# Will this change to a Trainium2 kernel pass its check?

The kernel runs 3 model parts in a row (dinov, qwen, clip) on the 8 cores of one Trainium2 chip. It is written with Tile and Bass and kept as a source tree under src/, which a build step joins into one file. The check builds it, runs it in the instruction-level simulator with the race detector on, and compares the outputs with a reference. The source before the change passes.

## The change

~~~diff
--- a/src/qwen/qkv.py
+++ b/src/qwen/qkv.py
@@ -2,7 +2,7 @@
 from src.common.names import ALU, BF16, F32, P
 from src.qwen.config import CT, E, HQ, KT, PT
 WAIT_KV = 7000
-FIRST_KV = (5000, 9500)
+FIRST_KV = (8000, 9500)
 def kv_slots(k, ch):
     span = slice(ch * CT + PT, (ch + 1) * CT)
     return [k.kT[:, span], k.vT[:, span]]
--- a/src/qwen/stages.py
+++ b/src/qwen/stages.py
@@ -32,7 +32,10 @@
     if l == 0:
         yield from residual(k, ch)
     k.drv.spawn(queries(k, l, ch), rank=0 if l == ch == 0 else 1)
-    if l == 0 and ch:
+    if l == ch == 0:
+        yield Need("qT", 0, 0, 1)
+        start.masks(k)
+    elif l == 0:
         yield Need("settled")
     yield from attention(k, l, ch)
     yield from project(k, l, ch)
--- a/src/qwen/start.py
+++ b/src/qwen/start.py
@@ -80,7 +80,6 @@
     yield 200, 0
     gain_columns(k)
     yield 100, 0
-    masks(k)
 def count_up(k):
     k.steps = k.tile("sq", [RP, 2, CORES, OT], F32, "steps")
     k.nc.gpsimd.iota(
~~~

## Review

The diff moves start.masks(k) out of a start generator into the layer-0 chain of src/qwen/stages.py, and raises the first value of FIRST_KV to 8000. Which tiles does masks write in src/qwen/start.py, on which engines, and what runs around the removed call?

~~~text
$ cat -n src/qwen/start.py | sed -n '1,80p'
1	import numpy as np
2	from src.common.matmul import copy_out, spread, turns
3	from src.common.names import ALU, BF16, CORES, ENG, F32, P
4	from src.common.softmax import paired, write_mask
5	from src.common.topology import arms
6	from src.common.vectors import Vectors, as_rows
7	from src.qwen.config import CHUNKS, CT, D, E, HQ, KT, LAYERS, NEG, OT, PT, RP, RT, T
8	def position_table():
9	    table = np.zeros((CORES, RP, RT + CORES), np.float32)
10	    for c in range(CORES):
11	        table[c, :, :RT] = paired(RT * RP, OT, c).reshape(RT, RP).T
12	        table[c, :, RT:] = [OT * (c ^ b) for b in range(CORES)]
13	    return table
14	def alloc(k):
15	    k.vec = Vectors(k.tile("prows", [P, P], BF16))
16	    k.vec.cols = k.tile("prm", [P, 2 * LAYERS * KT], F32)
17	    k.gpk = k.tile("gpk", [P, KT], BF16)
18	    k.brow = k.tile("brow", [P, (HQ + 2) * E], BF16)
19	    k.rope = k.tile("rope", [P, CHUNKS, 2, PT], BF16)
20	    k.mask = k.tile("mask", [RP, 1 + RT, CT], BF16)
21	    k.kT = k.tile("kT", [P, T], BF16)
22	    k.vT = k.tile("vT", [P, T], BF16)
23	    k.v = k.tile("v", [P, T // P, E], BF16)
24	    k.cs = k.tile("cs", [PT, CHUNKS, 4, E // 2], BF16)
25	    k.pos = k.tile("pos", [RP, RT + CORES], F32)
26	    k.xin = [k.tile(f"xin{ch}", [PT, D], BF16) for ch in range(CHUNKS)]
27	    k.x = [k.tile(f"x{ch}", [P, KT, OT], F32) for ch in range(CHUNKS)]
28	def token_rows(k):
29	    halves = [(ch, i) for ch in range(CHUNKS) for i in range(2)]
30	    return lambda rank: [(ch * CT + (rank ^ i) * OT, k.xin[ch][i * OT:(i + 1) * OT, :]) for ch, i in halves]
31	def load_small(k):
32	    small = k.stream.small
33	    small(k.gpk[:], k.ins["g_a"][0].rearrange("(p k) -> p k", k=KT))
34	    cos, sin = (k.ins[name].rearrange("(h t) d -> t h d", h=CHUNKS) for name in ("cos", "sin"))
35	    pos = k.nc.inline_tensor(position_table(), name="positions")
36	    for core in arms(k.tc, ENG.SP):
37	        for i in range(2):
38	            here, there = slice(i * OT, (i + 1) * OT), slice((core.rank ^ i) * OT, ((core.rank ^ i) + 1) * OT)
39	            small(k.cs[here, :, 0, :], cos[there, :, :])
40	            small(k.cs[here, :, 2, :], sin[there, :, :])
41	        small(k.pos[:], pos[core.rank])
42	def load_vectors(k):
43	    at = 0
44	    for name in ("b_k", "b_v", "b_q"):
45	        row = k.ins[name][0:1, :]
46	        k.stream.small(k.brow[0:1, at:at + row.shape[1]], row)
47	        at += row.shape[1]
48	    for name in ("g_a", "g_m", "b_q", "b_k", "b_v"):
49	        k.vec.load(k.stream, name, as_rows(k.ins[name]))
50	def zero_fills(k):
51	    nc = k.nc
52	    nc.vector.memset(k.brow[:], 0.0)
53	    nc.vector.memset(k.vec.rows[64:, :], 0.0)
54	    nc.vector.memset(k.mask[:, 0, :], 0.0)
55	    nc.vector.memset(k.v[:], 0.0)
56	def ahead(k):
57	    alloc(k)
58	    load_small(k)
59	    zero_fills(k)
60	    count_up(k)
61	    load_vectors(k)
62	def gain_columns(k):
63	    gains = 2 * LAYERS * KT
64	    ps = k.room("ps_prm", BF16, 0, 0)
65	    k.vec.turn(k.nc, ps, k.ident, gains)
66	    copy_out(k.nc.vector, k.vec.cols[:], ps[:, :gains])
67	def rope_tables(k):
68	    nc, half = k.nc, E // 2
69	    both = k.cs[:].rearrange("p c (i j) e -> p c i j e", i=2)
70	    copy_out(nc.vector, both[:, :, :, 1], both[:, :, :, 0])
71	    ps = k.room("ps_rope", BF16, 0, 0)
72	    view = ps[:, :2 * CHUNKS * PT].rearrange("p (c i t) -> p c i t", c=CHUNKS, i=2)
73	    src = lambda ch, i: k.cs[:, ch, 2 * i:2 * i + 2, :].rearrange("p a e -> p (a e)")
74	    turns(nc, k.ident, [(view[:, ch, i], src(ch, i)) for ch in range(CHUNKS) for i in range(2)])
75	    copy_out(nc.vector, k.rope[:, :, 0], view[:, :, 0])
76	    copy_out(nc.vector, k.rope[:half, :, 1], view[:half, :, 1])
77	    nc.vector.tensor_scalar_mul(k.rope[half:, :, 1], view[half:, :, 1], -1.0)
78	def tables(k):
79	    rope_tables(k)
80	    yield 200, 0
~~~

These lines show mask row block 0 zeroed by vector and k.pos loaded through k.stream.small, but not masks itself, which lies past line 80. Which tiles does masks read and write, and does anything follow the removed call in tables?

~~~text
$ cat -n src/qwen/start.py | sed -n '78,130p'
78	def tables(k):
79	    rope_tables(k)
80	    yield 200, 0
81	    gain_columns(k)
82	    yield 100, 0
83	    masks(k)
84	def count_up(k):
85	    k.steps = k.tile("sq", [RP, 2, CORES, OT], F32, "steps")
86	    k.nc.gpsimd.iota(
87	        k.steps[:, 0], pattern=[[0, CORES], [1, OT]], base=0, channel_multiplier=0, allow_small_or_imprecise_dtypes=True
88	    )
89	def masks(k):
90	    nc, keys = k.nc, k.steps[:, 1]
91	    nc.vector.tensor_tensor(out=keys, in0=k.steps[:, 0], in1=spread(k.pos[:, RT:], 2, OT), op=ALU.add)
92	    for r in range(RT):
93	        write_mask(nc, k.mask[:, 1 + r, :], keys.rearrange("p b t -> p (b t)"), k.pos[:, r:r + 1], NEG)
~~~

The lines show masks reading k.steps[:, 0] and writing k.steps[:, 1] on vector, and k.steps is made in count_up under the first name sq; nothing follows the removed call in tables. Who else takes sq or steps across src/?

~~~text
$ grep -rnE '"sq"|steps|def tile|def room|masks|\.mask\b|tables\(|FIRST_KV|"settled"|"qT"' src
src/qwen/stages.py:36:        yield Need("settled")
src/qwen/stages.py:44:    steps = [(l, ch) for l in range(LAYERS) for ch in range(CHUNKS)]
src/qwen/stages.py:45:    for i, (l, ch) in enumerate(steps):
src/qwen/stages.py:53:        solo = i + 1 == len(steps)
src/qwen/stages.py:62:            yield Need("h2", *steps[i + 1])
src/qwen/stages.py:63:            link(chain_landing(k, l + 1, ch, pair=True) + y_landing(k, *steps[i + 1]))
src/qwen/stages.py:66:            yield Need("h2", *steps[i + 1])
src/qwen/stages.py:67:            k.outbound.open(y_landing(k, *steps[i + 1]) + k.more)
src/qwen/stages.py:77:    yield Need("settled")
src/qwen/stages.py:107:    k.drv.post("settled")
src/qwen/stages.py:118:        k.drv.spawn(start.tables(k), rank=0)
src/qwen/norm.py:27:    sq = k.tile("sq", [PT, D], BF16)
src/qwen/config.py:27:        for name in ("h1", "qT", "mix", "h2", "hid", "h1in", "h2in", "orecv", "yin", "split"):
src/qwen/config.py:37:    def room(self, name, dtype, l, ch):
src/qwen/start.py:20:    k.mask = k.tile("mask", [RP, 1 + RT, CT], BF16)
src/qwen/start.py:54:    nc.vector.memset(k.mask[:, 0, :], 0.0)
src/qwen/start.py:67:def rope_tables(k):
src/qwen/start.py:78:def tables(k):
src/qwen/start.py:79:    rope_tables(k)
src/qwen/start.py:83:    masks(k)
src/qwen/start.py:85:    k.steps = k.tile("sq", [RP, 2, CORES, OT], F32, "steps")
src/qwen/start.py:87:        k.steps[:, 0], pattern=[[0, CORES], [1, OT]], base=0, channel_multiplier=0, allow_small_or_imprecise_dtypes=True
src/qwen/start.py:89:def masks(k):
src/qwen/start.py:90:    nc, keys = k.nc, k.steps[:, 1]
src/qwen/start.py:91:    nc.vector.tensor_tensor(out=keys, in0=k.steps[:, 0], in1=spread(k.pos[:, RT:], 2, OT), op=ALU.add)
src/qwen/start.py:93:        write_mask(nc, k.mask[:, 1 + r, :], keys.rearrange("p b t -> p (b t)"), k.pos[:, r:r + 1], NEG)
src/qwen/attention.py:33:        mask = k.mask[:, 0:r + 2:r + 1, :] if n > 1 else k.mask[:, 1 + r:2 + r, :]
src/qwen/attention.py:72:    yield Need("qT", l, ch, 0)
src/qwen/attention.py:80:        yield Need("qT", l, ch, 1)
src/qwen/attention.py:96:        yield Need("qT", l, ch, 1)
src/qwen/ffn.py:14:def tile_cols(k, l, which, m):
src/qwen/qkv.py:5:FIRST_KV = (5000, 9500)
src/qwen/qkv.py:42:    k.drv.post("kv", l, ch, wait=WAIT_KV if l else FIRST_KV[ch])
src/qwen/qkv.py:45:    qT = k.tile("qT", [P, HQ, PT], BF16, f"qT{l}_{ch}")
src/qwen/qkv.py:62:        k.drv.post("qT", l, ch, part, wait=120 + 1800)
src/main.py:8:def tile_stack_dinov_qwen_clip_kernel(tc, ins, outs):
src/common/sync.py:43:def relay(tc, name, made, taken, steps, reads, writes):
src/common/sync.py:46:        for make, _, _ in steps:
src/common/sync.py:48:        for i, (_, engine, take) in enumerate(steps):
src/common/driver.py:23:def pieces(steps, at_once=1):
(51 lines in all)
~~~

The grep shows that src/qwen/norm.py:27 also takes sq, and that k.steps is held there until masks. Who uses the norm's sq, on which engines, and does its call come before masks?

~~~text
$ cat -n src/qwen/norm.py | sed -n '1,60p'
1	from types import SimpleNamespace
2	from src.common.layer import EPS
3	from src.common.matmul import copy_out, spread, sums, turns
4	from src.common.names import ACTF, ALU, BF16, F32, P
5	from src.common.norm import column_sums, powers, rsqrt_by_pow, times
6	from src.qwen.config import D, E, HQ, KT, OT, PT
7	WAIT_H1 = 6500
8	def rstd_by_table(k, name, total, n):
9	    r = k.tile("rstd", [total.shape[0], n], F32, name)[:]
10	    powers(k.nc, [(r, -0.5)], total, r, k.eps[:total.shape[0], 0:1], scale=1.0 / D)
11	    return r
12	def rstd_by_pow(k, name, total):
13	    nc = k.nc
14	    r = k.tile("rcol", [OT, 2], F32, name)
15	    nc.vector.tensor_scalar(out=r[:, 0:1], in0=total, scalar1=1.0 / D, scalar2=EPS, op0=ALU.mult, op1=ALU.add)
16	    rsqrt_by_pow(nc, r[:, 1:2], r[:, 0:1], k.consts.minus_half[0:OT])
17	    dg = k.tile("rdiag", [OT, OT], F32, name + "_d")
18	    nc.vector.tensor_scalar_mul(dg[:], k.ident_f[:OT, :OT], r[:, 1:2])
19	    yield 0, 1500
20	    ps = k.room(name + "_b", F32, 1, 0)
21	    sums(nc, ps[:, :OT], [(k.ones_f[:OT], dg[:])])
22	    yield 100, 300
23	    return ps[:, :OT]
24	def first_norm(k, l, ch):
25	    nc = k.nc
26	    xin = k.xin[ch]
27	    sq = k.tile("sq", [PT, D], BF16)
28	    r = k.tile("r0", [PT, 4], F32, f"r0_{ch}")
29	    nc.scalar.activation(out=sq[:], in_=xin[:], func=ACTF.Square, accum_out=r[:, 0:1])
30	    powers(nc, [(r[:, 2:3], -0.5), (r[:, 3:4], 0.5)], r[:, 0:1], r[:, 1:2], k.eps[:PT], scale=1.0 / D)
31	    xps = k.room(f"ps_x{ch}", BF16, 0, 0)
32	    k.stream.passed(("x", ch), turns(nc, k.ident, [(xps[:, j * PT:(j + 1) * PT], xin[:, j:D:KT]) for j in range(KT)]))
33	    view = xps[:, :KT * PT].rearrange("p (k t) -> p k t", t=PT)
34	    h1 = k.tile("h1", [P, KT, PT], BF16, f"h1_0_{ch}")
35	    for ks in (slice(0, 6), slice(6, 12)):
36	        times(nc, h1[:, ks], view[:, ks], gain=k.gpk[:, ks])
37	    yield 1000, 300
38	    tables = k.tile("tab", [P, 3, PT], F32, f"tab{ch}")
39	    inv = k.tile("inv", [P, PT], BF16, f"inv{ch}")
40	    def finish():
41	        ps = k.room(f"ps_r{ch}", F32, 0, 0)
42	        for i in (1, 0):
43	            column = r[:, 2 + i:3 + i].to_broadcast([PT, P])
44	            sums(nc, ps[:, i * PT:(i + 1) * PT], [(column, k.ident_f[0:PT, 0:PT])])
45	        copy_out(nc.scalar, inv[:], ps[:, PT:2 * PT])
46	        copy_out(nc.scalar, tables[:, 2], ps[:, :PT])
47	        times(nc, tables[:, :2], k.rope[:, ch], row=ps[:, :PT])
48	    order = ["k", "v"] + [f"q{h}" for h in range(HQ)]
49	    bias = {name: (k.brow[:, i * E:(i + 1) * E], inv[:]) for i, name in enumerate(order)}
50	    k.h1[ch] = SimpleNamespace(at=lambda j: h1[:, j, :], rstd=tables[:, 2], tables=tables, bias=bias, finish=finish)
51	def residual(k, ch):
52	    ps = k.room(f"ps_res{ch}", BF16, 0, 0)
53	    turns(k.nc, k.ident, [(ps[:, j * OT:(j + 1) * OT], k.xin[ch][:OT, j * P:(j + 1) * P]) for j in range(KT)])
54	    copy_out(k.nc.scalar, k.x[ch][:].rearrange("p k t -> p (k t)"), ps[:, :KT * OT])
55	    yield 400, 0
56	def rstd_of(k, x, name, by_table):
57	    nc = k.nc
58	    sq, _ = k.source("osend", [P, KT, OT], name + "_sq")
59	    nc.scalar.activation(out=sq[:], in_=x[:], func=ACTF.Square)
60	    yield 0, 800
~~~

The first grep placed the edited chain and the spawn of start.tables in src/qwen/stages.py. In which order are norm, residual, queries, tables and attention spawned or run for layer 0 and chunks 0 and 1?

~~~text
$ cat -n src/qwen/stages.py | sed -n '1,80p'
1	from src.common.driver import Need, PeDriver, after
2	from src.common.exchange import Block
3	from src.common.matmul import warm
4	from src.common.names import BF16, CORES, ENG, P
5	from src.common.rows import Handover
6	from src.common.sync import follow
7	from src.qwen import loads, start
8	from src.qwen.attention import attention, project
9	from src.qwen.config import CHUNKS, KT, LAYERS, OT, Qwen
10	from src.qwen.ffn import BESIDE, down, finals, gate_up, solo_gate_up, y_landing
11	from src.qwen.norm import ffn_input, first_norm, later_norm, residual
12	from src.qwen.qkv import keys_values, kv_slots, queries
13	H2_WAIT = 1000
14	READS = 8
15	LAST_ROWS_WAIT = 5000
16	ROWS_WAIT = 3800
17	def chain_landing(k, l, ch, pair):
18	    n = k.split[ch] = 2 if l == ch == 0 else 1
19	    k.orecv[ch] = k.tile("orecv", [P, KT, OT], BF16, f"orecv{l}_{ch}")
20	    k.h2in[ch] = k.tile("h2all", [P, n, CORES, KT // n, OT], BF16, f"h2all{l}_{ch}")
21	    outs = [*kv_slots(k, ch), k.orecv[ch][:], *(k.h2in[ch][:, i] for i in range(n))]
22	    if pair:
23	        k.exchange.release(("h1", ch))
24	        k.h1in[ch] = k.tile("h1", [P, 2, KT, OT], BF16, f"h1_{l}_{ch}")
25	        outs.append(k.h1in[ch][:, 1])
26	    return Block(outs, 2 + n + pair, reads=READS)
27	def chain(k, l, ch):
28	    yield from (later_norm if l else first_norm)(k, l, ch)
29	    if l == 0 and ch:
30	        yield Need("alone")
31	    yield from keys_values(k, l, ch)
32	    if l == 0:
33	        yield from residual(k, ch)
34	    k.drv.spawn(queries(k, l, ch), rank=0 if l == ch == 0 else 1)
35	    if l == 0 and ch:
36	        yield Need("settled")
37	    yield from attention(k, l, ch)
38	    yield from project(k, l, ch)
39	    yield from ffn_input(k, l, ch, by_table=l == 0 and ch == 0)
40	    k.drv.post("sent", l, ch)
41	    k.drv.post("h2", l, ch, wait=H2_WAIT if l == ch == 0 else 6000)
42	def main(k):
43	    drv, link = k.drv, k.exchange.open
44	    steps = [(l, ch) for l in range(LAYERS) for ch in range(CHUNKS)]
45	    for i, (l, ch) in enumerate(steps):
46	        yield Need("h2", l, ch)
47	        if i == 0:
48	            yield Need("alone")
49	            k.early = False
50	            k.nc.scalar.preload_act_table_set("exp_and_others")
51	            drv.spawn(forward(k), rank=8, wait=3000)
52	        k.exchange.settle()
53	        solo = i + 1 == len(steps)
54	        yield from (solo_gate_up if solo else gate_up)(k, l, ch)
55	        if i == 0:
56	            yield Need("sent", 0, 1)
57	            yield Need("forwarded")
58	            k.inbound.image.land()
59	            link(y_landing(k, l, ch))
60	        yield from down(k, l, ch, solo)
61	        if l + 1 < LAYERS:
62	            yield Need("h2", *steps[i + 1])
63	            link(chain_landing(k, l + 1, ch, pair=True) + y_landing(k, *steps[i + 1]))
64	            drv.spawn(after(("y", l, ch), chain(k, l + 1, ch)), rank=1)
65	        elif ch == 0:
66	            yield Need("h2", *steps[i + 1])
67	            k.outbound.open(y_landing(k, *steps[i + 1]) + k.more)
68	            k.stream.passed("last pass", None)
69	            drv.post("out link")
70	            drv.spawn(after(("first rows",), beside_last(k)), rank=1)
71	    for event in [("beside",), *(("left", CHUNKS - 1, i) for i in range(BESIDE))]:
72	        yield Need(*event)
73	def beside_last(k):
74	    yield from k.beside
75	    k.drv.post("beside")
76	def forward(k):
77	    yield Need("settled")
78	    for piece in k.inbound.image.pieces(4):
79	        piece()
80	        yield 0, 5000
~~~

The first part of the answer: first_norm takes sq at norm.py:27 for both chunks and scalar writes it in Square. The second: masks now runs after queries(0, 0) part 1, and the spawns of tables and of the layer-0 chains stand past stages.py:80. In which order are they spawned, and with which ranks?

~~~text
$ cat -n src/qwen/stages.py | sed -n '81,140p'
81	    k.drv.post("forwarded")
82	def heat(k, n, cols=512):
83	    if k.early and k.alone and n:
84	        junk = k.whole("f", name=f"junk{k.nc.next_id()}")
85	        warm(k.nc, junk[:, :cols], k.ones[:], k.ones[:, 0:1].to_broadcast([P, cols]), n)
86	def context(*parts):
87	    k = Qwen(*parts)
88	    k.drv = PeDriver(idle=lambda now, until: heat(k, int((until - now) * 0.85 / 213), 256))
89	    k.stream.plan(loads.plan(k))
90	    return k
91	def ahead(k):
92	    start.ahead(k)
93	    first, second = (chain_landing(k, 0, ch, pair=False) for ch in range(CHUNKS))
94	    return Handover(k.exchange, [k.xin[:1], k.xin[1:]], start.token_rows(k)), first + second
95	def beside_start(k, pieces, inbound):
96	    for ours in (True, False):
97	        for pe in iter(pieces.__next__, None):
98	            yield max(pe, 0), max(-pe, 0)
99	        if ours:
100	            k.drv.spawn(last_rows(k, inbound), rank=0, wait=LAST_ROWS_WAIT)
101	    k.alone = True
102	    k.drv.post("alone")
103	    yield 0, 1500
104	    for part in range(len(inbound.image.own)):
105	        inbound.image.arrive(part)
106	    k.exchange.settle_reads(0)
107	    k.drv.post("settled")
108	def last_rows(k, inbound):
109	    inbound.hand.arrive(1)
110	    k.drv.post("rows")
111	    yield 0, 0
112	def run(k, pieces, inbound, outbound, behind, more, beside):
113	    k.inbound, k.outbound, k.more, k.beside = inbound, outbound, more, beside
114	    with k.tc.manual_schedule(engines={ENG.PE, ENG.Activation, ENG.DVE, ENG.Pool}):
115	        tables = k.nc.scalar.preload_act_table_set("natural_log_exp_and_others")
116	        follow(k.tc, tables, behind, "it would be loaded at once, and replaced by the set of dinov's SiLU")
117	        inbound.hand.arrive(0)
118	        k.drv.spawn(start.tables(k), rank=0)
119	        k.drv.spawn(chain(k, 0, 0), rank=1, wait=ROWS_WAIT)
120	        k.drv.spawn(beside_start(k, pieces, inbound), rank=2)
121	        k.drv.spawn(after(("rows",), after(("swapped", 0, 0), chain(k, 0, 1))), rank=1)
122	        k.drv.run(until=k.drv.spawn(main(k), rank=9))
~~~

The run lines answer it: tables is spawned first at rank 0, chain(0, 0) at rank 1 with wait 3800, chain(0, 1) after rows and swapped. first_norm(0, 0) can take sq before the moved masks reads steps. How does config resolve k.tile to a placed slot or pool?

~~~text
$ cat -n src/qwen/config.py | sed -n '1,75p'
1	from src.common.layer import Layer
2	from src.common.names import ALL_AXES, BF16, CORES, P
3	T, D, LAYERS = 640, 1536, 2
4	KT = D // P
5	CHUNKS = 2
6	CT = T // CHUNKS
7	OT = CT // CORES
8	PT = 2 * OT
9	HQ, E = 6, 128
10	ROWS = HQ * PT
11	RT, RP = 4, 120
12	F = 8960 // CORES
13	FT = 9
14	SCALE = 0.088388348
15	NEG = -1.0e37
16	NEXT_D = 1280
17	def rows_of(rank, ch):
18	    return [(ch * CT + rank * OT, OT)], slice(0, D)
19	def fw(m):
20	    return min(P, F - m * P)
21	class Qwen(Layer):
22	    def __init__(self, *parts):
23	        super().__init__(*parts)
24	        self.early = True
25	        self.alone = False
26	        self.turn = 0
27	        for name in ("h1", "qT", "mix", "h2", "hid", "h1in", "h2in", "orecv", "yin", "split"):
28	            setattr(self, name, {})
29	        self.turns = {}
30	        self.finals = []
31	    def source(self, slot, shape, name):
32	        turn = self.turns[slot] = 1 - self.turns.get(slot, 1)
33	        self.exchange.release((slot, turn))
34	        return self.tile(slot, shape, BF16, name), (slot, turn)
35	    def slot(self, name, l, ch):
36	        return f"{name}_e" if l == ch == 0 else name
37	    def room(self, name, dtype, l, ch):
38	        first = "f" if self.alone else "e"
39	        return self.whole(first if self.early and l == ch == 0 else "m", dtype, name)
40	def input_shard_spec():
41	    return {
42	        "w_q": (None, None, "hbm"),
43	        "w_k": (None, None, "hbm"),
44	        "w_v": (None, None, "hbm"),
45	        "b_q": (None, "hbm"),
46	        "b_k": (None, "hbm"),
47	        "b_v": (None, "hbm"),
48	        "w_o": (None, "hbm", None),
49	        "w_gate": (None, None, ALL_AXES),
50	        "w_up": (None, None, ALL_AXES),
51	        "w_down": (None, ALL_AXES, None),
52	    }
~~~

config.py shows Qwen inherits tile and whole from Layer in src/common/layer.py, so those lines do not show the slot. Where are the name sq and its buffer count placed in the memory plan?

~~~text
$ grep -rnE 'tile = |def whole|def release|\bsq\b|bufs|tile_pool|\.pool\(|mask' src
src/qwen/norm.py:27:    sq = k.tile("sq", [PT, D], BF16)
src/qwen/norm.py:29:    nc.scalar.activation(out=sq[:], in_=xin[:], func=ACTF.Square, accum_out=r[:, 0:1])
src/qwen/norm.py:58:    sq, _ = k.source("osend", [P, KT, OT], name + "_sq")
src/qwen/norm.py:59:    nc.scalar.activation(out=sq[:], in_=x[:], func=ACTF.Square)
src/qwen/norm.py:63:        column_sums(nc, ps[:, :OT], k.ones, sq[:])
src/qwen/norm.py:67:    sums(nc, ps[:OT, 0:1], [(sq[:, j, :], k.ones[:, 0:1]) for j in range(KT)])
src/qwen/start.py:4:from src.common.softmax import paired, write_mask
src/qwen/start.py:20:    k.mask = k.tile("mask", [RP, 1 + RT, CT], BF16)
src/qwen/start.py:54:    nc.vector.memset(k.mask[:, 0, :], 0.0)
src/qwen/start.py:83:    masks(k)
src/qwen/start.py:85:    k.steps = k.tile("sq", [RP, 2, CORES, OT], F32, "steps")
src/qwen/start.py:89:def masks(k):
src/qwen/start.py:93:        write_mask(nc, k.mask[:, 1 + r, :], keys.rearrange("p b t -> p (b t)"), k.pos[:, r:r + 1], NEG)
src/qwen/plan.py:5:        "kept", "down:passes", mask=3200, kT=1280, vT=1280, v=1280, prm=192, gpk=32, rope=640, pos=64, prows=256
src/qwen/plan.py:29:        "wd0", "down:chains", xin0=3072, xin1=3072, sq=3072, cs=1024, brow=2048, tab=(960, 2), sm_e=(1280, 4),
src/qwen/attention.py:33:        mask = k.mask[:, 0:r + 2:r + 1, :] if n > 1 else k.mask[:, 1 + r:2 + r, :]
src/qwen/attention.py:41:        self.max_of[r] = made.negate([(slice(None), s[:RP, :n, :CT], mask)], SCALE, -2 * NEG)
src/common/arena.py:27:    def __init__(self, start, size, bufs, life):
src/common/arena.py:29:        self.start, self.size, self.bufs, self.end = start, size, bufs, start + size * bufs
src/common/arena.py:48:            size, bufs = size if isinstance(size, tuple) else (size, 1)
src/common/arena.py:49:            slot = Slot(at, size, bufs, life)
src/common/arena.py:69:        return pool.tile(shape, dtype, name=name or tag, tag=tag, bufs=s.bufs, offset=s.start * unit)
src/common/arena.py:74:    def whole(self, slot, dtype=F32, name=None):
src/common/arena.py:80:        self.sbuf = stack.enter_context(tc.sbuf_pool(name="sbuf", bufs=1, reuse_waits="tile"))
src/common/arena.py:81:        self.psum = stack.enter_context(tc.psum_pool(name="psum", bufs=1, reuse_waits="tile"))
src/common/exchange.py:87:                dma_engine_mask=engines,
src/common/exchange.py:115:    def release(self, kind):
src/common/softmax.py:10:def mask_table(queries, keys, masked):
src/common/softmax.py:11:    return np.where(keys[None, :] <= queries[:, None], 0.0, masked).astype(np.float32)
src/common/softmax.py:12:def write_mask(nc, out, keys, query, masked):
src/common/softmax.py:13:    return nc.vector.tensor_scalar(out=out, in0=keys, scalar1=query, scalar2=masked, op0=ALU.is_gt, op1=ALU.mult)
src/common/softmax.py:20:        for i, (cols, scores, mask) in enumerate(parts):
src/common/softmax.py:23:            if mask is None:
src/common/softmax.py:29:                    out, scores, mask, scale=-scale, scalar=start, op0=ALU.add, op1=ALU.min, accum_out=least
src/common/topology.py:13:        assert not engines & ~peer.peer_dma_mask, (self.rank, rank, hex(engines), hex(peer.peer_dma_mask))
src/clip/norm.py:10:    tile = lambda name, dtype: k.tile(name, [P, MT, no], dtype)[:]
src/clip/start.py:8:from src.common.softmax import interleaved, mask_table
src/clip/start.py:10:def causal_masks():
src/clip/start.py:12:    both = lambda n, die: mask_table(at(n, die), np.concatenate([at(n, die), at(n, 1 - die)]), MASKED)
src/clip/start.py:14:def load_masks(k):
(59 lines in all)
~~~

plan.py:29 gives sq one plain size of 3072, and arena.py:48 turns a plain size into one buffer; arena.py:69 passes tag, bufs and offset to pool.tile, and arena.py:80 sets reuse_waits to tile. When a second tile of a one-buffer tag is made, where does the library or its docs say that the first is released, and what of later reads of it?

~~~text
$ grep -rnE 'reuse_waits|[Rr]elease.*(tag|slot|tile)|(tag|slot|tile).*released|stale' docs
(library or docs, not printed)
~~~

The grep points to docs/trainium-docs/programming-models/02-tile.md, line 246, where a release is made for each tile after all its accessors, and lines 69 and 278 on waits. Does that page show on whom a new tile in a one-buffer tag waits, and when in the build a cycle of such waits is refused?

~~~text
$ cat -n docs/trainium-docs/programming-models/02-tile.md | sed -n '230,292p'
(library or docs, not printed)
~~~

These lines show that Tile makes each release depend on all accessors of the tile, that a tile without a free slot gives a wait condition, and that a build can stop with a deadlock message; when a cycle is refused they do not detail. Does src/common/arena.py ask for a tagged slot as one release chain, or does it hide the sharing from Tile?

~~~text
$ cat -n src/common/arena.py | sed -n '24,84p'
24	    AREAS[_name] = END
25	    END += _size
26	class Slot:
27	    def __init__(self, start, size, bufs, life):
28	        first, _, last = life.partition(":")
29	        self.start, self.size, self.bufs, self.end = start, size, bufs, start + size * bufs
30	        self.first, self.last = STAGES.index(first), STAGES.index(last or first)
31	    def meets(self, other):
32	        bytes_meet = self.start < other.end and other.start < self.end
33	        return bytes_meet and self.first <= other.last and other.first <= self.last
34	class Plan:
35	    def __init__(self, layer, before=()):
36	        self.layer, self.sbuf, self.psum = layer, {}, {}
37	        self.places = dict(AREAS)
38	        for plan in before:
39	            self.places |= {f"{plan.layer}.{name}": slot.start for name, slot in plan.sbuf.items()}
40	            self.places |= {f"{plan.layer}.{name}.end": slot.end for name, slot in plan.sbuf.items()}
41	    def row(self, at, life, **slots):
42	        return self._row(self.sbuf, self.places.get(at, at), life, slots)
43	    def banks(self, at, life, **slots):
44	        return self._row(self.psum, at, life, slots)
45	    def _row(self, space, at, life, slots):
46	        for name, size in slots.items():
47	            assert name not in space, f"{self.layer}: slot {name} is planned twice"
48	            size, bufs = size if isinstance(size, tuple) else (size, 1)
49	            slot = Slot(at, size, bufs, life)
50	            if name != "_":
51	                space[name] = slot
52	                self.places[name] = slot.start
53	            at = slot.end
54	        return at
55	def check(plans, space, end):
56	    slots = [(f"{p.layer}.{name}", s) for p in plans for name, s in getattr(p, space).items()]
57	    for i, (name, s) in enumerate(slots):
58	        assert s.end <= end, f"{space}: {name} ends at {s.end}, behind {end}"
59	        for other, o in slots[:i]:
60	            assert not s.meets(o), f"{space}: {name} ({s.start}-{s.end}) and {other} ({o.start}-{o.end}) meet"
61	class Tiles:
62	    def __init__(self, arena, plan):
63	        self.arena, self.plan = arena, plan
64	    def _tile(self, pool, space, unit, slot, shape, dtype, name):
65	        s = space[slot]
66	        size = math.prod(shape[1:]) * mybir.dt.size(dtype)
67	        assert shape[0] <= P and size <= s.size * unit, f"{self.plan.layer}.{slot}: {shape} needs {size} bytes"
68	        tag = f"{self.plan.layer}_{slot}"
69	        return pool.tile(shape, dtype, name=name or tag, tag=tag, bufs=s.bufs, offset=s.start * unit)
70	    def tile(self, slot, shape, dtype, name=None):
71	        return self._tile(self.arena.sbuf, self.plan.sbuf, 1, slot, shape, dtype, name)
72	    def bank(self, slot, shape, dtype, name=None):
73	        return self._tile(self.arena.psum, self.plan.psum, BANK_BYTES, slot, shape, dtype, name)
74	    def whole(self, slot, dtype=F32, name=None):
75	        return self.bank(slot, [P, BANK_BYTES // mybir.dt.size(dtype)], dtype, name)
76	class Arena:
77	    def __init__(self, tc, stack, plans):
78	        check(plans, "sbuf", END)
79	        check(plans, "psum", 8)
80	        self.sbuf = stack.enter_context(tc.sbuf_pool(name="sbuf", bufs=1, reuse_waits="tile"))
81	        self.psum = stack.enter_context(tc.psum_pool(name="psum", bufs=1, reuse_waits="tile"))
82	        self.layers = {p.layer: Tiles(self, p) for p in plans}
~~~

arena.py:68-69 gives one tag per slot name with s.bufs copies in one pool, so steps and both norm sq tiles share one single-buffer tag, and nothing there hides it from Tile. Does the library show that a tile made later waits for the release of the earlier one, even with its readers issued afterwards, and reports a deadlock?

~~~text
$ grep -rnE '[Dd]eadlock|(released|release).*(before|until|wait)|(wait|wait for|slot).*releas' docs/trainium-docs/programming-models/02-tile.md
(library or docs, not printed)
~~~

Line 206 of the Tile page comes close: in a manual_schedule region, the compile stops with a deadlock message if the pool slot that an instruction needs is freed by nothing but work written behind it on its own engine. Here the Square is on scalar and masks on vector. The hazards are the sq slot, the mask written before attention, and the timing of FIRST_KV. Does the check refuse the build for the cycle on sq?

## Verdict

1. The change moves masks(k) from tables (start.py:83) into chain(0, 0), behind first_norm, keys_values, residual and the Need for qT part 1, and raises FIRST_KV[0] to 8000.
2. masks (start.py:89-93) reads and writes k.steps on vector. k.steps is a tile of slot sq (start.py:85); first_norm makes another sq tile at norm.py:27. plan.py:29 gives sq a plain 3072, which arena.py:48 and 69 make one buffer under one tag.
3. Before, run spawned tables at rank 0 and chain(0, 0) with wait 3800 (stages.py:118-119), so masks likely came before norm.py:27. Now chain itself writes first_norm first, whatever the waits.
4. The Tile page, line 246, makes a release depend on all accessors. The Square at norm.py:29 therefore waits for the late masks. Masks stands behind the vector work of the chain in the manual order of stages.py:114; that this work depends on the Square, through r and the rstd tables, is likely: the engines of powers and times were not read. Line 206 names the case of one engine; that a cycle over scalar and vector is refused in the same way is likely.
5. The mask itself is written before attention(0, 0) in the same chain (stages.py hunk), so it would be ready; its order for chunk 1 is open.
6. FIRST_KV is a wait value of drv.post (qkv.py:42); its effect was not read and stays open, with little weight.
7. The sq cycle weighs most: deadlock.

Forecast: deadlock.

## The check

~~~text
tile_stack_dinov_qwen_clip.py: 49 modules, 3672 lines
E   concourse.bass_interp.DeadlockException: Deadlock detected!
E   Tile w_up_1_0_18345 (needed by I-41410, InstRemoteWaitInc from src/common/sync.py:37) is waiting for a slot of tag 'qwen_wup0' of pool 'sbuf' (bufs=1); all of that tag's slots are held by w_up_0_0_11400.
E   Tile w_gate_1_0_18339 (needed by I-41405, InstRemoteWaitInc from src/common/sync.py:37) is waiting for a slot of tag 'qwen_wgate0' of pool 'sbuf' (bufs=1); all of that tag's slots are held by w_gate_0_0_11394.
E   Tile w_k_1_0_16924 (needed by I-41365, InstRemoteWaitInc from src/common/sync.py:37) is waiting for a slot of tag 'qwen_wk' of pool 'sbuf' (bufs=1); all of that tag's slots are held by w_k_0_0_6003.
E   Tile w_v_1_0_16929 (needed by I-41370, InstRemoteWaitInc from src/common/sync.py:37) is waiting for a slot of tag 'qwen_wv' of pool 'sbuf' (bufs=1); all of that tag's slots are held by w_v_0_0_6008.
E   Tile w_q_1_0_16934 (needed by I-41375, InstRemoteWaitInc from src/common/sync.py:37) is waiting for a slot of tag 'qwen_wq' of pool 'sbuf' (bufs=4); all of that tag's slots are held by w_q_0_0_6013, w_q_0_1_6018, w_q_0_2_6023, w_q_0_3_6028.
E   Tile w_o_1_1_17296 (needed by I-41400, InstRemoteWaitInc from src/common/sync.py:37) is waiting for a slot of tag 'qwen_wo1' of pool 'sbuf' (bufs=1); all of that tag's slots are held by w_o_0_1_10460.
E   Tile w_o_1_0_17289 (needed by I-41395, InstRemoteWaitInc from src/common/sync.py:37) is waiting for a slot of tag 'qwen_wo0' of pool 'sbuf' (bufs=1); all of that tag's slots are held by w_o_0_0_10453.
E   Tile qwen_sq_10989 (needed by I-10991, InstActivation from src/qwen/norm.py:29) is waiting for a slot of tag 'qwen_sq' (without tag= or offset=, a tile's tag is its name) of pool 'sbuf' (bufs=1); all of that tag's slots are held by steps_7974.
E   Tile w_gate_0_1_15203 (needed by I-41305, InstRemoteWaitInc from src/common/sync.py:37) is waiting for a slot of tag 'qwen_wgate1' of pool 'sbuf' (bufs=1); live tiles on the bytes of that tag's free slots: w_w_down_0_6_5645.
E   Tile w_up_0_1_15209 (needed by I-41310, InstRemoteWaitInc from src/common/sync.py:37) is waiting for a slot of tag 'qwen_wup1' of pool 'sbuf' (bufs=1); live tiles on the bytes of that tag's free slots: w_w_down_0_7_5650.
E   Tile w_gate_0_2_15215 (needed by I-41315, InstRemoteWaitInc from src/common/sync.py:37) is waiting for a slot of tag 'qwen_wgate2' of pool 'sbuf' (bufs=1); live tiles on the bytes of that tag's free slots: w_w_down_0_0_4873.
E   Tile w_up_0_2_15221 (needed by I-41320, InstRemoteWaitInc from src/common/sync.py:37) is waiting for a slot of tag 'qwen_wup2' of pool 'sbuf' (bufs=1); live tiles on the bytes of that tag's free slots: w_w_down_0_5_4898.
E   Tile w_gate_0_3_15227 (needed by I-41325, InstRemoteWaitInc from src/common/sync.py:37) is waiting for a slot of tag 'qwen_wgate3' of pool 'sbuf' (bufs=1); live tiles on the bytes of that tag's free slots: w_w_down_0_4_4893.
E   Tile w_up_0_3_15233 (needed by I-41330, InstRemoteWaitInc from src/common/sync.py:37) is waiting for a slot of tag 'qwen_wup3' of pool 'sbuf' (bufs=1); live tiles on the bytes of that tag's free slots: w_w_down_0_3_4888.
E   Tile w_gate_0_4_15239 (needed by I-41335, InstRemoteWaitInc from src/common/sync.py:37) is waiting for a slot of tag 'qwen_wgate4' of pool 'sbuf' (bufs=1); live tiles on the bytes of that tag's free slots: w_w_down_0_2_4883.
E   Tile w_up_0_4_15245 (needed by I-41340, InstRemoteWaitInc from src/common/sync.py:37) is waiting for a slot of tag 'qwen_wup4' of pool 'sbuf' (bufs=1); live tiles on the bytes of that tag's free slots: w_w_down_0_2_4883.
E   Tile first_raw_20735 (needed by I-20736, InstDMACopy from src/common/stream.py:35) is waiting for a slot of tag 'clip_first_raw' of pool 'sbuf' (bufs=1); live tiles on the bytes of that tag's free slots: qwen_mask_6678.
E   Tile clip_vec_rows1_20738 (needed by I-20739, InstDMACopy from src/common/stream.py:35) is waiting for a slot of tag 'clip_vec_rows1' (without tag= or offset=, a tile's tag is its name) of pool 'sbuf' (bufs=1); live tiles on the bytes of that tag's free slots: qwen_mask_6678.
E   Tile clip_vec_rows2_20747 (needed by I-20748, InstDMACopy from src/common/stream.py:35) is waiting for a slot of tag 'clip_vec_rows2' (without tag= or offset=, a tile's tag is its name) of pool 'sbuf' (bufs=1); live tiles on the bytes of that tag's free slots: qwen_mask_6678.
E   Tile clip_vec_rows0_20752 (needed by I-20753, InstDMACopy from src/common/stream.py:35) is waiting for a slot of tag 'clip_vec_rows0' (without tag= or offset=, a tile's tag is its name) of pool 'sbuf' (bufs=1); live tiles on the bytes of that tag's free slots: qwen_mask_6678.
E   If the tiles on a line above must be live at the same time, raise bufs= for their tag or give some of them another tag.
E   If tiles on the same bytes must be live at the same time, give one of them other bytes, for example with offset= or a larger ring window.
Core 0 deadlocked waiting for tile slot w_up_1_0_18345 (space=SB, bytes=786432, tag=Some("qwen_wup0_sbuf_95")) in I-41410
Core 0 deadlocked waiting for tile slot w_gate_1_0_18339 (space=SB, bytes=786432, tag=Some("qwen_wgate0_sbuf_95")) in I-41405
Core 0 deadlocked waiting for tile slot w_k_1_0_16924 (space=SB, bytes=393216, tag=Some("qwen_wk_sbuf_95")) in I-41365
Core 0 deadlocked waiting for tile slot w_v_1_0_16929 (space=SB, bytes=393216, tag=Some("qwen_wv_sbuf_95")) in I-41370
Core 0 deadlocked waiting for tile slot w_q_1_0_16934 (space=SB, bytes=589824, tag=Some("qwen_wq_sbuf_95")) in I-41375
Core 0 deadlocked waiting for tile slot w_o_1_1_17296 (space=SB, bytes=1179648, tag=Some("qwen_wo1_sbuf_95")) in I-41400
Core 0 deadlocked waiting for tile slot w_o_1_0_17289 (space=SB, bytes=1179648, tag=Some("qwen_wo0_sbuf_95")) in I-41395
Core 0 deadlocked waiting for tile slot qwen_sq_10989 (space=SB, bytes=393216, tag=Some("qwen_sq_sbuf_95")) in I-10991
Core 0 deadlocked waiting for tile slot w_gate_0_1_15203 (space=SB, bytes=786432, tag=Some("qwen_wgate1_sbuf_95")) in I-41305
Core 0 deadlocked waiting for tile slot w_up_0_1_15209 (space=SB, bytes=786432, tag=Some("qwen_wup1_sbuf_95")) in I-41310
Core 0 deadlocked waiting for tile slot w_gate_0_2_15215 (space=SB, bytes=786432, tag=Some("qwen_wgate2_sbuf_95")) in I-41315
Core 0 deadlocked waiting for tile slot w_up_0_2_15221 (space=SB, bytes=786432, tag=Some("qwen_wup2_sbuf_95")) in I-41320
Core 0 deadlocked waiting for tile slot w_gate_0_3_15227 (space=SB, bytes=786432, tag=Some("qwen_wgate3_sbuf_95")) in I-41325
Core 0 deadlocked waiting for tile slot w_up_0_3_15233 (space=SB, bytes=786432, tag=Some("qwen_wup3_sbuf_95")) in I-41330
Core 0 deadlocked waiting for tile slot w_gate_0_4_15239 (space=SB, bytes=294912, tag=Some("qwen_wgate4_sbuf_95")) in I-41335
Core 0 deadlocked waiting for tile slot w_up_0_4_15245 (space=SB, bytes=294912, tag=Some("qwen_wup4_sbuf_95")) in I-41340
Core 0 deadlocked waiting for tile slot firs
~~~

## Finding the cause

The check answers yes: the build stops with a deadlock, and qwen_sq_10989, needed by the Square at norm.py:29, waits for the slot held by steps_7974. One cure that keeps the late masks gives steps other bytes. Does src/qwen/plan.py leave 2560 bytes free for the time from start until masks?

~~~text
$ cat -n src/qwen/plan.py | sed -n '1,60p'
1	from src.common.arena import Plan
2	def plan(before):
3	    p = Plan("qwen", before)
4	    at = p.row(
5	        "kept", "down:passes", mask=3200, kT=1280, vT=1280, v=1280, prm=192, gpk=32, rope=640, pos=64, prows=256
6	    )
7	    at = p.row(at, "down:tail", x0=1920, x1=1920)
8	    p.row(at, "second:passes", r0=(32, 2), inv=(160, 2))
9	    p.row("small", "second:passes", rstd=(160, 2), rcol=(32, 2), rdiag=(160, 2))
10	    p.row("early", "passes:last", wgate1=6144, wup1=6144)
11	    p.row("queue", "gates2:passes", wk=3072, wv=3072, wq=(4608, 4))
12	    p.row("wq", "down:last", _=18432, wgate0=6144, wup0=6144)
13	    at = p.row("late", "passes:last", hid=5760)
14	    at = p.row(at, "passes:tail", ysend=(2560, 2), ysum=2560)
15	    at = p.row(at, "passes:last", th=(1280, 2))
16	    at = p.row(at, "last:tail", xb=(320, 4))
17	    p.row(at, "chains:passes", pT=4800, p=(1280, 2), nrm=1920, mix=(960, 2))
18	    p.row(
19	        "dinov.y.end", "second:passes", qT=(960, 2), h1=(1920, 2), ropea3=960, ropeb3=960, ropea1=320, ropeb1=320,
20	        top=(32, 4),
21	    )
22	    at = p.row("wide", "down:last", h2all=(7680, 2))
23	    at = p.row(at, "down:passes", orecv=(960, 2), wo0=9216, wo1=9216)
24	    at = p.row(at, "passes:last", wd0=6912, wd1=6912, wd2=6912, wd3=6912)
25	    p.row(at, "second", nrm_e=1920)
26	    p.row(p.row(at, "chains:passes", sm=(2560, 2)), "second:passes", osend=(960, 2), h2=(960, 2))
27	    p.row(at, "last:tail", rows=(1024, 8))
28	    p.row(
29	        "wd0", "down:chains", xin0=3072, xin1=3072, sq=3072, cs=1024, brow=2048, tab=(960, 2), sm_e=(1280, 4),
30	        pT_e=4800, p_e=(640, 4), mix_e=960,
31	    )
32	    at = p.row("right", "passes:last", wgate2=6144, wup2=6144, wgate3=6144, wup3=6144, wgate4=2304, wup4=2304)
33	    p.row(at, "passes:tail", yrecv=7680)
34	    p.banks(0, "second:passes", s=2)
35	    p.banks(2, "second", e=(1, 3))
36	    p.banks(2, "chains:last", f=(1, 4))
37	    p.banks(6, "chains:passes", m=(1, 2))
38	    p.banks(7, "last:tail", o=1)
39	    return p
~~~

plan.py:29-30 packs the row from wd0 in the stages down to chains, with sq one of its slots, and pT_e of 4800 bytes beside it in one copy. The grep of masks showed the mask reader in src/qwen/attention.py:33. When does attention take the tiles with the ending _e, and could one of them hold steps until masks has run?

~~~text
$ cat -n src/qwen/attention.py | sed -n '1,80p'
1	from src.common.driver import Need
2	from src.common.matmul import copy_out, sums, turns
3	from src.common.names import ALU, BF16, F32, P
4	from src.common.softmax import ScoreTile, turned
5	from src.common.sync import apart
6	from src.qwen.config import CHUNKS, CT, E, HQ, KT, NEG, OT, PT, ROWS, RP, RT, SCALE, T
7	from src.qwen.stages import heat
8	WAIT_O = 6000
9	HEAT_TURN, HEAT_MIX = 3, 1
10	class Softmax:
11	    def __init__(self, k, l, ch):
12	        self.k, self.l, self.ch, self.n = k, l, ch, ch + 1
13	        self.keys = self.n * CT
14	        self.blocks = [(at, min(P, self.keys - at)) for at in range(0, self.keys, P)]
15	        self.full = sum(size == P for at, size in self.blocks)
16	        self.first = l == ch == 0
17	        self.pT = k.tile(k.slot("pT", l, ch), [P, T // P, ROWS], BF16, f"pT{l}_{ch}")
18	        self.made, self.max_of, self.both = {}, {}, None
19	    def bank(self, r):
20	        k, name = self.k, f"ps_s{self.l}_{self.ch}_{r}"
21	        if self.first and r >= 2:
22	            return k.room(name, F32, self.l, self.ch).rearrange("p (o t) -> p o t", o=1)
23	        if self.n > 1 or r % 2 == 0:
24	            self.both = k.bank("s", [P, CHUNKS, 512], F32, name)
25	        return self.both if self.n > 1 else self.both[:, r % 2:r % 2 + 1]
26	    def score(self, r):
27	        k, nc, l, ch, n = self.k, self.k.nc, self.l, self.ch, self.n
28	        s, shared = self.bank(r), n == 1 and r % 2 and not (self.first and r >= 2)
29	        for c in range(n):
30	            pair = (k.qT[ch][:, r * RP:(r + 1) * RP], k.kT[:, c * CT:(c + 1) * CT])
31	            mm, = sums(nc, s[:RP, c, :CT], [pair])
32	        k.stream.passed(("s", l, ch, r), mm)
33	        mask = k.mask[:, 0:r + 2:r + 1, :] if n > 1 else k.mask[:, 1 + r:2 + r, :]
34	        room = 1 if self.first else CHUNKS
35	        sm = k.tile(k.slot("sm", l, ch), [RP, room, CT], F32, f"sm{l}_{ch}_{r}")
36	        top = k.tile("top", [RP, 4], F32, f"top{l}_{ch}_{r}")
37	        p = k.tile(k.slot("p", l, ch), [RP, room * CT], BF16, f"p{l}_{ch}_{r}")
38	        self.made[r] = made = ScoreTile(nc, sm[:, :n], p[:, :self.keys], top[:])
39	        if shared:
40	            apart(k.tc, mm, self.max_of[r - 1], "the two score tiles are on banks of their own")
41	        self.max_of[r] = made.negate([(slice(None), s[:RP, :n, :CT], mask)], SCALE, -2 * NEG)
42	        made.exponentiate()
43	    def normalize(self, r):
44	        self.made[r].invert()
45	        self.made[r].normalize(self.k.nc.vector)
46	    def turn(self, r):
47	        k, nc, full = self.k, self.k.nc, self.full
48	        view = k.room(f"ps_p{self.l}_{self.ch}_{r}", BF16, self.l, self.ch)[:].rearrange("p (b r) -> p b r", r=P)
49	        turned(nc, k.ident, view, self.made[r].probs, self.blocks)
50	        rows = slice(r * RP, (r + 1) * RP)
51	        engine = nc.vector if self.first and r >= 2 else nc.scalar
52	        copy_out(engine, self.pT[:, :full, rows], view[:, :full, :RP])
53	        for b, (at, size) in enumerate(self.blocks):
54	            if size < P:
55	                copy_out(engine, self.pT[:size, b, rows], view[:size, b, :RP])
56	def turn_values(k, l, ch, sx):
57	    nc, blocks, full = k.nc, sx.blocks, sx.full
58	    first = ch * (CT // P)
59	    ps = k.room(f"ps_vT{l}_{ch}", BF16, l, ch)
60	    for b, (at, size) in enumerate(blocks[first:]):
61	        turns(nc, k.ident, [(ps[:size, b * E:(b + 1) * E], k.vT[:, at:at + size])])
62	    def copy():
63	        whole = full - first
64	        copy_out(nc.vector, k.v[:, first:full].rearrange("p b e -> p (b e)"), ps[:, :whole * E])
65	        if blocks[-1][1] < P:
66	            size = blocks[-1][1]
67	            copy_out(nc.vector, k.v[:size, full], ps[:size, whole * E:(whole + 1) * E])
68	    return copy
69	def attention(k, l, ch):
70	    nc = k.nc
71	    yield Need("kv", l, ch)
72	    yield Need("qT", l, ch, 0)
73	    sx = Softmax(k, l, ch)
74	    n, blocks = sx.n, sx.blocks
75	    sx.score(0)
76	    yield 164 * n, 0 if n == 1 else 900
77	    sx.score(1)
78	    yield 164 * n, 0
79	    if sx.first:
80	        yield Need("qT", l, ch, 1)
~~~

attention.py:17, 35 and 37 take pT, sm and p through k.slot, so pT_e is taken by attention(0, 0), which the changed chain enters after start.masks. A cure also requires the qT event of part 1 to be reached without attention. Does queries in src/qwen/qkv.py post it on its own terms?

~~~text
$ cat -n src/qwen/qkv.py | sed -n '1,64p'
1	from src.common.matmul import copy_out, spread, sums
2	from src.common.names import ALU, BF16, F32, P
3	from src.qwen.config import CT, E, HQ, KT, PT
4	WAIT_KV = 7000
5	FIRST_KV = (8000, 9500)
6	def kv_slots(k, ch):
7	    span = slice(ch * CT + PT, (ch + 1) * CT)
8	    return [k.kT[:, span], k.vT[:, span]]
9	def kv_exchange(k, ch):
10	    own = slice(ch * CT, ch * CT + PT)
11	    slot = lambda s: slice(ch * CT + s * PT, ch * CT + (s + 1) * PT)
12	    moves = lambda rank: [(t[:, own], {rank ^ 2 * s: t[:, slot(s)]}) for s in (2, 3, 1) for t in (k.kT, k.vT)]
13	    k.exchange.post(moves, kv_slots(k, ch), kind=("kv", ch), sources=[k.kT[:, own], k.vT[:, own]])
14	def rope_into(k, out, src, tables, heads):
15	    nc = k.nc
16	    lo, hi = slice(0, E // 2), slice(E // 2, E)
17	    a, b = (k.tile(f"{n}{heads}", [P, heads, PT], F32) for n in ("ropea", "ropeb"))
18	    for to, of in ((lo, hi), (hi, lo)):
19	        nc.vector.tensor_tensor(out=b[to], in0=src[of], in1=spread(tables[of, 1], 1, heads), op=ALU.mult)
20	    nc.vector.tensor_tensor(out=a[:], in0=src, in1=spread(tables[:, 0], 1, heads), op=ALU.mult)
21	    nc.vector.tensor_tensor(out=out, in0=a[:], in1=b[:], op=ALU.add)
22	def keys_values(k, l, ch):
23	    nc, h1 = k.nc, k.h1[ch]
24	    ps = [k.room(f"ps_{what}{l}_{ch}", F32, l, ch)[:, :PT] for what in "kv"]
25	    own = slice(ch * CT, ch * CT + PT)
26	    if h1.finish:
27	        h1.finish()
28	        yield 500, 0
29	    for i, what in enumerate("kv"):
30	        w, = k.weights[what, l]
31	        sums(nc, ps[i], [(w[:, j, :], h1.at(j)) for j in range(KT)], last=False)
32	    for i, what in enumerate("kv"):
33	        sums(nc, ps[i], [h1.bias[what]], first=False)
34	    yield 1100, 0
35	    k.exchange.release(("kv", ch))
36	    rope_into(k, k.kT[:, own].unsqueeze(1), ps[0].unsqueeze(1), h1.tables, 1)
37	    if h1.rstd is None:
38	        copy_out(nc.scalar, k.vT[:, own], ps[1])
39	    else:
40	        nc.vector.tensor_tensor(out=k.vT[:, own], in0=ps[1], in1=h1.rstd, op=ALU.mult)
41	    kv_exchange(k, ch)
42	    k.drv.post("kv", l, ch, wait=WAIT_KV if l else FIRST_KV[ch])
43	def queries(k, l, ch):
44	    nc, w, h1 = k.nc, k.weights["q", l], k.h1[ch]
45	    qT = k.tile("qT", [P, HQ, PT], BF16, f"qT{l}_{ch}")
46	    k.qT[ch] = qT[:].rearrange("p h t -> p (h t)")
47	    for part in range(2):
48	        ps = k.room(f"ps_q{l}_{ch}_{part}", F32, l, ch)
49	        acc = lambda i: ps[:, i * PT:(i + 1) * PT]
50	        for half in range(2):
51	            for j in range(half * 6, half * 6 + 6):
52	                for i in range(3):
53	                    pair = (w[j // 3][:, j % 3, (3 * part + i) * E:(3 * part + i + 1) * E], h1.at(j))
54	                    mm, = sums(nc, acc(i), [pair], first=j == i == 0, last=False, skip_group_check=True)
55	                    if j % 6 == i == 0:
56	                        k.stream.passed(("q", l, ch, 2 * part + half), mm)
57	            yield 740, 0
58	        for i in range(3):
59	            sums(nc, acc(i), [h1.bias[f"q{part * 3 + i}"]], first=False, skip_group_check=True)
60	        src = ps[:, :3 * PT].rearrange("p (h t) -> p h t", t=PT)
61	        rope_into(k, qT[:, part * 3:part * 3 + 3], src, h1.tables, 3)
62	        k.drv.post("qT", l, ch, part, wait=120 + 1800)
63	        yield 120, 0
~~~

qkv.py:47-63 answers it: queries posts qT for both parts without anything from attention. The cure in view puts steps in pT_e, whose row in plan.py has the life of sq. Do other layers' plans hold bytes of that wd0 row in a stage between down and chains?

~~~text
$ grep -rnE '\.row\(|STAGES|_size|pT_e|AREAS|Plan\(' src
src/qwen/plan.py:3:    p = Plan("qwen", before)
src/qwen/plan.py:4:    at = p.row(
src/qwen/plan.py:7:    at = p.row(at, "down:tail", x0=1920, x1=1920)
src/qwen/plan.py:8:    p.row(at, "second:passes", r0=(32, 2), inv=(160, 2))
src/qwen/plan.py:9:    p.row("small", "second:passes", rstd=(160, 2), rcol=(32, 2), rdiag=(160, 2))
src/qwen/plan.py:10:    p.row("early", "passes:last", wgate1=6144, wup1=6144)
src/qwen/plan.py:11:    p.row("queue", "gates2:passes", wk=3072, wv=3072, wq=(4608, 4))
src/qwen/plan.py:12:    p.row("wq", "down:last", _=18432, wgate0=6144, wup0=6144)
src/qwen/plan.py:13:    at = p.row("late", "passes:last", hid=5760)
src/qwen/plan.py:14:    at = p.row(at, "passes:tail", ysend=(2560, 2), ysum=2560)
src/qwen/plan.py:15:    at = p.row(at, "passes:last", th=(1280, 2))
src/qwen/plan.py:16:    at = p.row(at, "last:tail", xb=(320, 4))
src/qwen/plan.py:17:    p.row(at, "chains:passes", pT=4800, p=(1280, 2), nrm=1920, mix=(960, 2))
src/qwen/plan.py:18:    p.row(
src/qwen/plan.py:22:    at = p.row("wide", "down:last", h2all=(7680, 2))
src/qwen/plan.py:23:    at = p.row(at, "down:passes", orecv=(960, 2), wo0=9216, wo1=9216)
src/qwen/plan.py:24:    at = p.row(at, "passes:last", wd0=6912, wd1=6912, wd2=6912, wd3=6912)
src/qwen/plan.py:25:    p.row(at, "second", nrm_e=1920)
src/qwen/plan.py:26:    p.row(p.row(at, "chains:passes", sm=(2560, 2)), "second:passes", osend=(960, 2), h2=(960, 2))
src/qwen/plan.py:27:    p.row(at, "last:tail", rows=(1024, 8))
src/qwen/plan.py:28:    p.row(
src/qwen/plan.py:30:        pT_e=4800, p_e=(640, 4), mix_e=960,
src/qwen/plan.py:32:    at = p.row("right", "passes:last", wgate2=6144, wup2=6144, wgate3=6144, wup3=6144, wgate4=2304, wup4=2304)
src/qwen/plan.py:33:    p.row(at, "passes:tail", yrecv=7680)
src/common/layer.py:5:    p = Plan("shared")
src/common/layer.py:6:    p.row("shared", "ln1:rest", ident=256, ident_f=512, ones=256, ones_f=512, eps=32, minus_half=32)
src/common/arena.py:4:STAGES = (
src/common/arena.py:22:AREAS, END = {}, 0
src/common/arena.py:23:for _name, _size in SIZES.items():
src/common/arena.py:24:    AREAS[_name] = END
src/common/arena.py:25:    END += _size
src/common/arena.py:30:        self.first, self.last = STAGES.index(first), STAGES.index(last or first)
src/common/arena.py:37:        self.places = dict(AREAS)
src/clip/plan.py:3:    p = Plan("clip", before)
src/clip/plan.py:7:    p.row(
src/clip/plan.py:12:    p.row("qwen.x0", "start:rest", x_b=1280, x_c=640, part_c=1280, **named(768, own[:2], "b"), kown_c=384)
src/clip/plan.py:13:    p.row("qwen.wgate1", "tail:rest", probs=(1280, 7), **named(768, own, "a"), vown_a=640)
src/clip/plan.py:14:    p.row("qwen.wk", "last:rest", w_k=6400, w_v=6400, mask_run=2560, w_q=7680)
src/clip/plan.py:15:    at = p.row("qwen.wgate0", "tail:rest", pt=(2048, 2))
src/clip/plan.py:17:    p.row(at, "start:rest", **others, koth0_c=384, koth1_c=384, v_tail0=640, v_tail1=640, mix_b=768)
(72 lines in all)
~~~

The cut list shows no dinov plan, so earlier users of those bytes stay unread; arena.py:55-60 asserts that no slots meet in a stage, and pT_e has the life of sq. attention.py:17 takes pT_e behind masks, and the 2560 bytes of steps (2 x 8 x 40 x 4) fit in its 4800. Does the kernel pass with steps in pT_e?

The message says that qwen_sq_10989, needed by the Square at norm.py:29, waits for the one slot of tag qwen_sq, held by steps_7974. count_up makes steps in slot sq (start.py), and first_norm makes its own sq at norm.py:27. The change moved masks, the last user of steps, behind first_norm, keys_values, residual and queries of the same chain. The slot is thus freed by vector work that stands behind work which, through the Square, needs the slot. The moved start.masks(k) call in stages.py set it off. The weight tiles and the clip tiles in the message are likely consequences. Slot pT_e (plan.py:30, 4800 bytes) is taken by attention(0, 0), which the chain enters after masks.

~~~diff
--- a/src/qwen/start.py
+++ b/src/qwen/start.py
@@ -81,7 +81,7 @@
     gain_columns(k)
     yield 100, 0
 def count_up(k):
-    k.steps = k.tile("sq", [RP, 2, CORES, OT], F32, "steps")
+    k.steps = k.tile("pT_e", [RP, 2, CORES, OT], F32, "steps")
     k.nc.gpsimd.iota(
         k.steps[:, 0], pattern=[[0, CORES], [1, OT]], base=0, channel_multiplier=0, allow_small_or_imprecise_dtypes=True
     )
~~~

The build likely completes, since steps is released by masks before attention(0, 0) takes pT_e, and the Square finds sq free. The outputs likely match the reference. The weak point is the unread earlier tenant of the bytes of pT_e, on which the iota could wait.

~~~text
tile_stack_dinov_qwen_clip.py: 49 modules, 3672 lines
Relative error of output 0 in the simulator: 2.994e-03
Relative error of output 1 in the simulator: 5.941e-03
Relative error of output 2 in the simulator: 6.088e-03
1 passed
~~~

## Why

The build stopped with a deadlock: qwen_sq_10989, needed by the Square at norm.py:29, waited for the one buffer of slot sq, held by steps_7974. The last user of steps is masks, on vector. The changed chain(0, 0) calls it behind first_norm, which makes the next sq tile, and behind the vector work of rope_into, which reads tables built from the r column that the Square starts. With steps moved to pT_e, and the late masks and FIRST_KV of 8000 kept, the check passed, which bears the sq cycle out. The runs do not isolate how each weight and clip tile in the message hangs on it. In these runs the build failed where the last use of steps was written behind the first use of the next tile in its one-buffer slot, and held where it was written before that.

Read before the verdict: src/qwen/start.py:1-80, src/qwen/start.py:78-130, src/qwen/norm.py:1-60, src/qwen/stages.py:1-80, src/qwen/stages.py:81-140, src/qwen/config.py:1-75, docs/trainium-docs/programming-models/02-tile.md:230-292, src/common/arena.py:24-84.
